# Will this change to a Trainium2 kernel pass its check?

The kernel runs 3 model parts in a row (internlm, longf, tinymoe) on the 8 cores of one Trainium2 chip. It is written with Tile and Bass and kept as a source tree under src/, which a build step joins into one file. The check builds it, runs it in the instruction-level simulator with the race detector on, and compares the outputs with a reference. The source before the change passes.

## The change

~~~diff
--- a/src/longf/near.py
+++ b/src/longf/near.py
@@ -73,7 +73,7 @@
     rows.gather(link, plan.near_out_rows[:], plan.near_rows[:])
 def keep_rows(k, plan, which):
     source, op, name = ((plan.near_rows, ALU.mult, "g_m"), (plan.own_out, ALU.add, "b_m"))[which]
-    spread = half_tiles(k, "spread", NEAR_OWN)
+    spread = [k.sums.take("spread", [NEAR_OWN, HALF], F32) for _ in range(2)]
     wide_chain(k, spread, [(k.consts.row(ROW_NORMS + NORMS.index(name), ROWS, NEAR_OWN), plan.rows[:])], True, True)
     for half, bank in zip(HALVES, spread):
         k.nc.vector.tensor_tensor(plan.own_out[:, half], source[:, half], bank[:], op)
--- a/src/score.py
+++ b/src/score.py
@@ -80,16 +80,16 @@
     near_attend(0), mix(4), near_attend(1), near(0), warm(2), near_attend(2), near_attend(3),
     flip_rows(), weigh2(0), mark(2), load_small(), load_lift(0, 1, after=2), load_lift(1, after=2), near_out(4),
     near(1), far_out(3), near(2), far_out(2), near(3), near(4), near(5), near(6),
-    weigh2(1), merge_gains(), flip2(3), project2(3),
-    near(7), near(8), mark_sent(3), load_lower(0, after=3), load_lift(2), flip_heads2(3), far_out(4), far_out(0), near_out(0), load_own(),
+    weigh2(1), far_out(4), merge_gains(), far_out(0),
+    near(7), near_out(0), near(8), mark_sent(3), flip2(3), project2(3), load_lower(0, after=3), load_lift(2), flip_heads2(3), load_own(),
 )
 TINYMOE = (
     flip3(), keep3(), far_out(1), links(1), weigh2(2), lift(0, 0), flip_weights2(0), lift(0, 1), mix2(0), flip_weights2(1), weigh2(3),
     lift(0, 2), mix2(1), flip_weights2(2), lift(0, 3), mix2(2), flip_weights2(3), lift(1, 0), mix2(3), own(0), load_lower(1), load_lift(3),
-    load_lower(2), scales(), send_far(), lift(1, 1), lift(1, 2), factors(), gate(0), lift(1, 3), gate(1), near(9),
-    spread_norm(0), spread_norm(1), near(10), lower(0), lift(2, 0), lift(2, 1), own(1), lift(2, 2), lift(2, 3), own(2), mark_sent(6),
-    load_lift(4, after=6), load_lower(3), load_lower(4), gate(2), lower(1), expert(3), own_lift(0), own_lift(1), own_lift(2),
+    load_lower(2), load_lift(4), scales(), send_far(), near(9), lift(1, 1), lift(1, 2), near(10), factors(), gate(0), lift(1, 3), gate(1),
+    spread_norm(0), spread_norm(1), lower(0), lift(2, 0), lift(2, 1), own(1), lift(2, 2), lift(2, 3), own(2), mark_sent(6),
+    load_lower(3, after=6), load_lower(4), gate(2), lower(1), expert(3), own_lift(0), own_lift(1), own_lift(2),
     own_lower(0), own_lower(1), own(3), own_lower(2), own_lower(3), own(4),
-    store_near(1, 2, 3, 4), store_far(), expert(4), lower(4), finish(0), own(5), own(6), finish(1), finish(2),
+    store_near(1, 2, 3, 4), store_far(), expert(4), lower(4), finish(0), own(5), own(6), wake(8), finish(1), finish(2),
 )
 
--- a/src/tinymoe/output.py
+++ b/src/tinymoe/output.py
@@ -19,7 +19,13 @@
     for c, total in enumerate(plan.totals):
         columns = slice(c * BANK_COLUMNS, (c + 1) * BANK_COLUMNS)
         k.nc.tensor.matmul(total[:], lhsT=owners, rhs=plan.parts[:, columns], start=False, stop=True, skip_group_check=True)
-        copy(k.nc, ("act", "dve", "act")[c], mine[:, columns], total[:])
+        if c < len(plan.totals) - 1:
+            copy(k.nc, ("act", "dve")[c], mine[:, columns], total[:])
+            continue
+        half = BANK_COLUMNS // 2
+        for n, engine in enumerate(("act", "dve")):
+            some = slice(n * half, (n + 1) * half)
+            copy(k.nc, engine, mine[:, columns][:, some], total[:, some])
     plan.landed = link.to_first([plan.y_all[:]], [(lambda rank: plan.y_all[rank * OWN : (rank + 1) * OWN, :], mine)])
 def store(k, plan):
     k.nc.sync.dma_start(out=k.outs[2][:, :], in_=plan.y_all[:])
~~~

## Review

The diff reorders steps in src/score.py, moves the "spread" tiles of keep_rows from half_tiles to k.sums.take, and splits the last copy in output.py. This look reads src/score.py from line 1 to line 80: where do the step names and wake come from?

~~~text
$ cat -n src/score.py | sed -n '1,80p'
1	from typing import NamedTuple
2	class Step(NamedTuple):
3	    name: str
4	    numbers: tuple
5	    after: int | None
6	def step(name):
7	    return lambda *numbers, after=None: Step(name, numbers, after)
8	stats = step("stats")
9	flip = step("flip")
10	spread_gain = step("spread_gain")
11	scale = step("scale")
12	load_w_o = step("load_w_o")
13	project = step("project")
14	turn = step("turn")
15	flip_heads = step("flip_heads")
16	weigh = step("weigh")
17	flip_weights = step("flip_weights")
18	mix = step("mix")
19	begin_weights = step("begin_weights")
20	end_weights = step("end_weights")
21	near_out = step("near_out")
22	far_out = step("far_out")
23	send_far = step("send_far")
24	store_near = step("store_near")
25	store_far = step("store_far")
26	late_consts = step("late_consts")
27	near_consts = step("near_consts")
28	flip2 = step("flip2")
29	project2 = step("project2")
30	flip_heads2 = step("flip_heads2")
31	links = step("links")
32	load_own = step("load_own")
33	weigh2 = step("weigh2")
34	flip_weights2 = step("flip_weights2")
35	mix2 = step("mix2")
36	near_attend = step("near_attend")
37	near = step("near")
38	own = step("own")
39	own_lift = step("own_lift")
40	own_lower = step("own_lower")
41	spread_norm = step("spread_norm")
42	mark = step("mark")
43	mark_sent = step("mark_sent")
44	hold_sends = step("hold_sends")
45	wake = step("wake")
46	warm = step("warm")
47	load_heads = step("load_heads")
48	load_biases = step("load_biases")
49	load_rows = step("load_rows")
50	load_small = step("load_small")
51	flip_rows = step("flip_rows")
52	scales = step("scales")
53	merge_gains = step("merge_gains")
54	keep3 = step("keep3")
55	flip3 = step("flip3")
56	factors = step("factors")
57	lift = step("lift")
58	gate = step("gate")
59	lower = step("lower")
60	expert = step("expert")
61	finish = step("finish")
62	load_lift = step("load_lift")
63	load_lower = step("load_lower")
64	INTERNLM = (
65	    spread_gain(), wake(20), scale(0), flip(0), stats(0), load_biases(), load_rows(),
66	    project(0, 0), project(0, 1), scale(1), flip(1), stats(1), scale(2), project(0, 2), project(0, 3), turn(0), load_w_o(), stats(2),
67	    load_heads(), project(1, 0), project(1, 1), flip(2), project(1, 2), scale(3), flip_heads(0), weigh(0), project(1, 3),
68	    turn(1), stats(3),
69	    project(2, 0), project(2, 1), flip_heads(1), flip_weights(0), flip(3), weigh(1), mix(0), project(2, 2), scale(4),
70	    project(2, 3), turn(2), stats(4), late_consts(),
71	    project(3, 0), flip_heads(2), flip_weights(1), project(3, 1), mix(1), weigh(2), flip(4), project(3, 2), project(3, 3),
72	    turn(3), flip_weights(2), project(4, 0), flip_heads(3), mix(2), weigh(3), project(4, 1), project(4, 2), project(4, 3),
73	    flip_weights(3), turn(4), mix(3), near_out(1), flip_heads(4), begin_weights(4), near_out(2), end_weights(4), near_out(3),
74	)
75	CROSSING = (
76	    links(0), near_consts(), flip2(0), project2(0), flip2(1), flip_heads2(0), project2(1), flip2(2), mark(1),
77	    load_lift(0, 0, after=1), flip_heads2(1), project2(2), flip_weights(4), flip_heads2(2),
78	)
79	LONGF = (
80	    near_attend(0), mix(4), near_attend(1), near(0), warm(2), near_attend(2), near_attend(3),
~~~

src/score.py lists steps as data; wake, mark_sent and load_lift take numbers and an optional after, and wake(20) already stands second in INTERNLM, after spread_gain(). Those lines do not show what runs them. This grep, following those names, asks where in src/ wake, mark_sent, hold_sends, after and the k.sums pool are handled.

~~~text
$ grep -rnE 'wake|mark_sent|hold_sends|\.after|sums|half_tiles|"spread"|TINYMOE|marks' src
src/tinymoe/tokens.py:32:    total = k.sums.take("squares", [TOKENS, 1], F32)
src/tinymoe/tokens.py:43:    root = k.sums.take("root", [P, TOKENS], F32)
src/tinymoe/tokens.py:46:    factor = k.sums.take("factor", [P, EXPERTS, TOKENS], F32)
src/tinymoe/experts.py:11:def lift(k, plan, x, quarter, sums):
src/tinymoe/experts.py:14:        sums += lift_banks(k, 1)
src/tinymoe/experts.py:15:    lift_matrix(k, plan, (plan.gate, plan.up)[which][x], sums[which], (2 * half, 2 * half + 1))
src/tinymoe/experts.py:16:def gate(k, plan, x, sums):
src/tinymoe/experts.py:20:    nc.vector.tensor_tensor(gated[:], sums[0][:], plan.root[:].unsqueeze(1).to_broadcast(wide), ALU.mult)
src/tinymoe/experts.py:22:    nc.vector.tensor_tensor(lifted[:], sums[1][:], plan.factor[:, x, :].unsqueeze(1).to_broadcast(wide), ALU.mult)
src/tinymoe/experts.py:25:def lower(k, plan, x, hidden, sums):
src/tinymoe/experts.py:26:    for c, bank in enumerate(sums):
src/tinymoe/output.py:5:def partial(k, plan, sums):
src/tinymoe/output.py:6:    for c, bank in enumerate(sums):
src/tinymoe/pipeline.py:10:    def step(self, k, plan, x, before, sums):
src/tinymoe/pipeline.py:19:            (self.lowered, 1): [plan.down[x - 1], before, *sums, plan.hT],
src/tinymoe/pipeline.py:24:            lower(k, plan, x - 1, before, sums).then_inc(self.lowered, 1)
src/score.py:43:mark_sent = step("mark_sent")
src/score.py:44:hold_sends = step("hold_sends")
src/score.py:45:wake = step("wake")
src/score.py:65:    spread_gain(), wake(20), scale(0), flip(0), stats(0), load_biases(), load_rows(),
src/score.py:84:    near(7), near(8), mark_sent(3), load_lower(0, after=3), load_lift(2), flip_heads2(3), far_out(4), far_out(0), near_out(0), load_own(),
src/score.py:86:TINYMOE = (
src/score.py:90:    spread_norm(0), spread_norm(1), near(10), lower(0), lift(2, 0), lift(2, 1), own(1), lift(2, 2), lift(2, 3), own(2), mark_sent(6),
src/schedule.py:42:            self.mark = step.after
src/schedule.py:91:            lambda: near.norm_sums(k, self.link, p),
src/schedule.py:111:            "mark": lambda n: k.marks.pass_by(k.nc.tensor, n),
src/schedule.py:112:            "mark_sent": lambda n: k.marks.pass_by(k.nc.gpsimd, n),
src/schedule.py:113:            "hold_sends": lambda n: k.marks.hold_sends(n),
src/schedule.py:115:            "wake": lambda n: keep_warm(k.nc, k.flips.take("warm", [P, P], F32)[:], k.consts.ident[:], n),
src/schedule.py:139:        sums, hidden = {}, {}
src/schedule.py:142:                experts3.lift(k, p, x, quarter, sums.setdefault(x, []))
src/schedule.py:144:            hidden[x] = experts3.gate(k, p, x, sums[x])
src/schedule.py:147:            hidden[x] = pipeline.step(k, p, x, hidden[x - 1], self.sums)
src/schedule.py:150:                self.sums = experts3.output_banks(k)
src/schedule.py:151:            experts3.lower(k, p, x, hidden[x], self.sums)
src/schedule.py:153:            lambda: (output3.partial(k, p, self.sums), output3.scatter(self.link, p), output3.residual(k, p, self.two.own_out)),
src/schedule.py:181:        for steps in (score.INTERNLM, score.CROSSING, score.LONGF, score.TINYMOE):
src/internlm/attention.py:37:    out = (k.sums if i == TILES - 1 else k.mixes).take("mix", [HEAD, QUERIES, P], F32)
src/common/stream.py:11:    def __init__(self, tc, marks, ring=12, soft=5):
src/common/stream.py:12:        self.tc, self.nc, self.marks, self.count = tc, tc.nc, marks, 0
(61 lines in all)
~~~

The grep shows src/schedule.py dispatching wake to keep_warm on k.flips.take("warm"), mark_sent to k.marks.pass_by on gpsimd, with the steps run at line 181. It did not show where step.after is spent. This look, from those lines, asks which functions the moved near, far_out, near_out and load steps call.

~~~text
$ cat -n src/schedule.py | sed -n '30,109p'
30	class Schedule:
31	    def __init__(self, k):
32	        self.k = k
33	        self.one, self.two, self.three = Plan1(k), Plan2(k), Plan3(k)
34	        self.links = ExitStack()
35	        self.link = self.mark = None
36	        self.steps = self.internlm() | self.longf() | self.tinymoe()
37	    def connect(self, outs, sends, stream=None, spare=0):
38	        self.links.close()
39	        self.link = self.links.enter_context(exchange(self.k.tc, outs, sends, stream, spare))
40	    def play(self, steps):
41	        for step in steps:
42	            self.mark = step.after
43	            self.steps[step.name](*step.numbers)
44	    def load(self, loads):
45	        self.k.stream.load(loads, self.mark)
46	    def begin(self):
47	        self.load(loads1.first_loads(self.k, self.one))
48	        self.core, self.pool_core = self.k.nc.sync.partition_id(), self.k.nc.gpsimd.partition_id()
49	        self.connect([t[:] for t in self.one.mix_all[:-1] + [self.one.y_near[i] for i in (1, 2, 3)]], 2 * TILES1 - 3, spare=LATER_SENDS)
50	    def internlm(self):
51	        k, p = self.k, self.one
52	        return {
53	            "load_w_o": lambda: self.load(loads1.output_loads(k, p, self.pool_core)),
54	            "stats": lambda i: tokens1.statistics(k, p, i, self.pool_core),
55	            "flip": lambda i: tokens1.flip_tokens(k, p, i),
56	            "spread_gain": lambda: tokens1.spread_gain(k, p),
57	            "scale": lambda i: tokens1.scale_tokens(k, p, i),
58	            "project": lambda i, q: qkv1.project(k, p, i, range(q * QUARTER, (q + 1) * QUARTER)),
59	            "turn": lambda i: qkv1.turn_heads(k, p, i),
60	            "flip_heads": lambda i: qkv1.flip_heads(k, p, i),
61	            "weigh": lambda i: attention1.weigh(k, p, i),
62	            "begin_weights": lambda i: attention1.begin_weights(k, p, i),
63	            "end_weights": lambda i: attention1.end_weights(k, p, i),
64	            "flip_weights": lambda i: attention1.flip_weights(k, p, i),
65	            "mix": lambda i: attention1.mix_values(k, self.link, p, i),
66	            "near_out": lambda i: output1.project_near(k, self.link, p, i),
67	            "far_out": lambda i: output1.project_far(k, p, i),
68	            "send_far": lambda: output1.send_far(self.link, p),
69	            "store_near": lambda *tiles: output1.store_near(k, p, tiles),
70	            "store_far": lambda: output1.store_far(k, self.link, p),
71	        }
72	    def longf(self):
73	        k, p = self.k, self.two
74	        def near_links():
75	            arrivals = (p.near_mix_all, p.near_parts, p.near_out_rows, self.one.mix_all[-1], self.one.y_near[4])
76	            self.connect([t[:] for t in arrivals], 5, "near")
77	        def last_links():
78	            arrivals = (p.mix_all, p.midT_all, *p.parts, self.three.parts, self.three.y_all)
79	            self.connect([*(t[:] for t in arrivals), self.one.far[:, :, :]], 8, "last")
80	        group = attention2.near_group()
81	        tile = attention2.tile_group
82	        near_steps = (
83	            lambda: near.begin_projection(k, p, self.one),
84	            lambda: near.end_projection(k, p),
85	            lambda: near.norm_mid(k, p),
86	            lambda: near.flip_mid(k, p),
87	            lambda: near.lift(k, p),
88	            lambda: near.begin_lower(k, p),
89	            lambda: near.lower(k, self.link, p),
90	            lambda: near.sum_parts(k, p),
91	            lambda: near.norm_sums(k, self.link, p),
92	            lambda: near.keep_rows(k, p, 0),
93	            lambda: near.keep_rows(k, p, 1),
94	        )
95	        near_attention = (
96	            lambda: attention2.score_heads(k, p, group),
97	            lambda: attention2.soften(k, p, group),
98	            lambda: attention2.flip_weights(k, p, group),
99	            lambda: (attention2.mix_values(k, p, group, p.near_mix[:]), attention2.gather_near(self.link, p)),
100	        )
101	        own_steps = (
102	            lambda: attention2.scatter_own(self.link, p),
103	            lambda: own.project(k, p),
104	            lambda: own.gather_mid(k, self.link, p),
105	            lambda: own.scatter_parts(self.link, p, 0),
106	            lambda: own.scatter_parts(self.link, p, 1),
107	            lambda: own.finish(k, p),
108	            lambda: own.send(self.link, p),
109	        )
~~~

The look leaves the remaining step tables of src/schedule.py open from line 110 on, where wake, lower, gate, finish and partial are bound. This look, from the same lines, asks how those bindings use k.flips, self.sums and the marks, and what surrounds the run at line 181.

~~~text
$ cat -n src/schedule.py | sed -n '110,189p'
110	        return {
111	            "mark": lambda n: k.marks.pass_by(k.nc.tensor, n),
112	            "mark_sent": lambda n: k.marks.pass_by(k.nc.gpsimd, n),
113	            "hold_sends": lambda n: k.marks.hold_sends(n),
114	            "late_consts": lambda: k.consts.late(),
115	            "wake": lambda n: keep_warm(k.nc, k.flips.take("warm", [P, P], F32)[:], k.consts.ident[:], n),
116	            "warm": lambda n, bank=0: keep_warm(k.nc, k.arena.psum("warm", [P, 512], F32, bank)[:], p.w_o[:, 0, 0:512], 2 * n),
117	            "near_consts": lambda: near.constants(k, p),
118	            "flip_rows": lambda: params2.flip_rows(k, p),
119	            "spread_norm": lambda n: own.spread_norm(k, p, n),
120	            "flip2": lambda j: tokens2.flip_tokens(k, p, self.one, j),
121	            "project2": lambda j: qkv2.project(k, p, j),
122	            "flip_heads2": lambda j: qkv2.flip_heads(k, p, j),
123	            "links": lambda n: (near_links, last_links)[n](),
124	            "load_heads": lambda: self.load(loads2.head_loads(k, p, self.pool_core)),
125	            "load_biases": lambda: self.load(loads2.bias_loads(k, p, self.core)),
126	            "load_rows": lambda: self.load(loads2.row_loads(k, p)),
127	            "load_own": lambda: loads2.load_own_rows(k, p, self.one),
128	            "weigh2": lambda j: attention2.weigh(k, p, tile(j)),
129	            "flip_weights2": lambda j: attention2.flip_weights(k, p, tile(j)),
130	            "mix2": lambda j: attention2.mix_values(k, p, tile(j), attention2.owned(p, j)),
131	            "near_attend": lambda n: near_attention[n](),
132	            "near": lambda n: near_steps[n](),
133	            "own": lambda n: own_steps[n](),
134	            "own_lift": lambda f: own.lift(k, p, f),
135	            "own_lower": lambda j: [own.lower(k, p, j, h) for h in range(2)],
136	        }
137	    def tinymoe(self):
138	        k, p = self.k, self.three
139	        sums, hidden = {}, {}
140	        def lift(x, *quarters):
141	            for quarter in quarters or range(4):
142	                experts3.lift(k, p, x, quarter, sums.setdefault(x, []))
143	        def gate(x):
144	            hidden[x] = experts3.gate(k, p, x, sums[x])
145	        pipeline = Pipeline(k.tc)
146	        def step(x):
147	            hidden[x] = pipeline.step(k, p, x, hidden[x - 1], self.sums)
148	        def lower(x):
149	            if x == 0:
150	                self.sums = experts3.output_banks(k)
151	            experts3.lower(k, p, x, hidden[x], self.sums)
152	        last_steps = (
153	            lambda: (output3.partial(k, p, self.sums), output3.scatter(self.link, p), output3.residual(k, p, self.two.own_out)),
154	            lambda: output3.finish(k, self.link, p, self.two.near_owners[:]),
155	            lambda: self.link.collect(
156	                [self.two.landed, p.landed],
157	                lambda: (own.store_output(k, self.two), output3.store(k, p)),
158	                ENGINE.SP,
159	                ENGINE.Activation,
160	            ),
161	        )
162	        return {
163	            "load_small": lambda: self.load(loads3.small_loads(k, p)),
164	            "load_lift": lambda x, *which: self.load(loads3.lift_loads(k, p, x, which or (0, 1))),
165	            "load_lower": lambda x: self.load(loads3.lower_loads(k, p, x)),
166	            "merge_gains": lambda: tokens3.merge_gains(k, p, self.two),
167	            "flip3": lambda: tokens3.flip_tokens(k, p, self.two),
168	            "keep3": lambda: tokens3.keep_tokens(k, p, self.two),
169	            "scales": lambda: tokens3.scales(k, p),
170	            "factors": lambda: tokens3.factors(k, p),
171	            "lift": lift,
172	            "gate": gate,
173	            "lower": lower,
174	            "expert": step,
175	            "finish": lambda n: last_steps[n](),
176	        }
177	def run(tc, ins, outs, stack):
178	    with tc.manual_schedule():
179	        s = Schedule(Program(tc, ins, outs, stack))
180	        s.begin()
181	        for steps in (score.INTERNLM, score.CROSSING, score.LONGF, score.TINYMOE):
182	            s.play(steps)
183	        s.links.close()
~~~

The bindings show wake drawing a fresh "warm" tile from k.flips, self.sums set from output_banks and handed to lower and partial, and line 182 playing the step tuples in order; loads go to k.stream with the mark. Program(tc, ins, outs, stack) at src/schedule.py line 179 holds the pools. Where is that class, and where are the pools and flips, sums, marks defined?

~~~text
$ cat -n src/common/program.py | sed -n '1,60p'
1	from src.common.arena import END, SMALL, Area, Arena, Banks
2	from src.common.consts import Consts
3	from src.common.order import Marks
4	from src.common.stream import Stream
5	CONSTANTS_END = SMALL + 1312
6	class Program:
7	    def __init__(self, tc, ins, outs, stack):
8	        self.tc, self.nc, self.ins, self.outs = tc, tc.nc, ins, outs
9	        self.arena = Arena(tc, stack)
10	        self.consts = Consts(self.nc, Area(self.arena, SMALL, CONSTANTS_END))
11	        self.marks = Marks(tc)
12	        self.stream = Stream(tc, self.marks)
13	        self.flips = Banks(self.arena, [0, 1])
14	        self.spread = Banks(self.arena, [2, 3, 4, 5])
15	        self.pairs = Banks(self.arena, [2, 3])
16	        self.wide = Banks(self.arena, [2, 3, 4, 5], width=2)
17	        self.turns = Banks(self.arena, [5, 4])
18	        self.mixes = Banks(self.arena, [5])
19	        self.heads = Banks(self.arena, [6, 7])
20	        self.outputs = Banks(self.arena, [7])
21	        self.far = Banks(self.arena, [6, 7])
22	        self.near = Banks(self.arena, [2, 3])
23	        self.scores = Banks(self.arena, [4, 5, 0, 1, 4, 5, 4, 5, 4, 5])
24	        self.sums = Banks(self.arena, [6, 7])
25	        self.lifts = Banks(self.arena, [2, 3, 4, 5])
26	        self.lone = Banks(self.arena, [0])
27	        self.own = Banks(self.arena, [0, 4, 5])
28	    def area(self, start=CONSTANTS_END, end=END):
29	        return Area(self.arena, start, end)
~~~

Program imports Arena, Banks from common/arena and Marks, Stream from common/order and common/stream; k.sums is Banks on 6 and 7, k.flips on 0 and 1, k.far also on 6 and 7. This look, from those imports, asks how Banks.take rotates.

~~~text
$ cat -n src/common/arena.py | sed -n '1,80p'
1	from math import prod
2	from src.common.types import BYTES
3	SLOT = 36_864
4	A, B, C, D = (n * SLOT for n in range(4))
5	SMALL = 4 * SLOT
6	END = 212_800
7	BANK = 2048
8	PHASES = ("load", "attn1", "proj1", "attn2", "crit2", "ffn2", "moe", "moe2", "out")
9	def size_of(shape, dtype):
10	    return -(-prod(shape[1:]) * BYTES[dtype] // 32) * 32
11	class Arena:
12	    def __init__(self, tc, stack):
13	        self.pool = stack.enter_context(tc.sbuf_pool(name="arena", bufs=1))
14	        self.banks = stack.enter_context(tc.psum_pool(name="banks", bufs=1))
15	        self.spots = []
16	        self.count = 0
17	    def fresh(self, name):
18	        self.count += 1
19	        return f"{name}_{self.count}"
20	    def claim(self, name, at, size, life):
21	        first, last = (PHASES.index(x) for x in (life.split("-") * 2)[:2])
22	        assert at % 32 == 0 and at + size <= END, (name, at, size)
23	        for other, lo, hi, since, until in self.spots:
24	            clash = at < hi and lo < at + size and first <= until and since <= last
25	            assert not clash, f"{name} and {other} share bytes"
26	        self.spots.append((name, at, at + size, first, last))
27	    def put(self, name, shape, dtype, at):
28	        label = self.fresh(name)
29	        return self.pool.tile(list(shape), dtype, name=label, tag=label, offset=at)
30	    def sbuf(self, name, shape, dtype, at, life):
31	        self.claim(name, at, size_of(shape, dtype), life)
32	        return self.put(name, shape, dtype, at)
33	    def psum(self, name, shape, dtype, bank):
34	        assert bank + -(-prod(shape[1:]) * BYTES[dtype] // BANK) <= 8, name
35	        label = self.fresh(name)
36	        return self.banks.tile(list(shape), dtype, name=label, tag=label, offset=bank * BANK)
37	class Area:
38	    def __init__(self, arena, start, end):
39	        self.arena, self.at, self.end = arena, start, end
40	    def _room(self, name, shape, dtype, count=1):
41	        at = self.at
42	        self.at += size_of(shape, dtype) * count
43	        assert self.at <= self.end, f"{name} ends at {self.at}, past {self.end}"
44	        return at
45	    def take(self, name, shape, dtype, life):
46	        return self.arena.sbuf(name, shape, dtype, self._room(name, shape, dtype), life)
47	    def ring(self, name, shape, dtype, count, life):
48	        return Ring(self.arena, name, shape, dtype, self._room(name, shape, dtype, count), count, life)
49	class Banks:
50	    def __init__(self, arena, banks, width=1):
51	        self.arena, self.places, self.turn = arena, banks[::width], 0
52	    def take(self, name, shape, dtype):
53	        bank = self.places[self.turn % len(self.places)]
54	        self.turn += 1
55	        return self.arena.psum(name, shape, dtype, bank)
56	class Ring:
57	    def __init__(self, arena, name, shape, dtype, at, count, life):
58	        self.arena, self.name, self.shape, self.dtype, self.at, self.count, self.turn = arena, name, list(shape), dtype, at, count, 0
59	        self.size = size_of(shape, dtype)
60	        arena.claim(name, at, self.size * count, life)
61	    def take(self):
62	        at = self.at + self.size * (self.turn % self.count)
63	        self.turn += 1
64	        return self.arena.put(self.name, self.shape, self.dtype, at)
~~~

The pools of src/common/program.py share banks: sums and far on 6 and 7, flips and scores on 0 and 1. That file did not show who draws from them. Following k.sums.take, this look asks for every take and psum placement in src/ plus the helpers half_tiles, lift_banks, output_banks, keep_warm and copy.

~~~text
$ grep -rnE '\.take\(|\.psum\(|def (half_tiles|lift_banks|output_banks|keep_warm|copy|wide_chain|pass_by|tiles)\b|BANK_COLUMNS =|half_tiles\(' src
src/tinymoe/tokens.py:19:        bank = k.flips.take("flip", [P, SOURCE_STEPS // 2, TOKENS], BF16)
src/tinymoe/tokens.py:32:    total = k.sums.take("squares", [TOKENS, 1], F32)
src/tinymoe/tokens.py:43:    root = k.sums.take("root", [P, TOKENS], F32)
src/tinymoe/tokens.py:46:    factor = k.sums.take("factor", [P, EXPERTS, TOKENS], F32)
src/tinymoe/experts.py:5:def lift_banks(k, count=2):
src/tinymoe/experts.py:6:    return [k.lifts.take("lift", [P, HIDDEN_STEPS, TOKENS], F32) for _ in range(count)]
src/tinymoe/experts.py:18:    gated, lifted, hidden = plan.gated.take(), plan.lifted.take(), plan.hidden.take()
src/tinymoe/experts.py:32:def output_banks(k):
src/tinymoe/experts.py:33:    return [k.arena.psum("down3", [TOKENS, BANK_COLUMNS], F32, bank) for bank in (1, 6, 7)][: WIDTH // BANK_COLUMNS]
src/tinymoe/config.py:9:BANK_COLUMNS = 512
src/tinymoe/output.py:11:    plan.totals = [k.arena.psum("total3", [OWN, BANK_COLUMNS], F32, bank) for bank in (1, 6, 7)]
src/tinymoe/plan.py:22:        self.hT = s.take("hT", [P, STEPS, TOKENS], BF16, "moe-moe2")
src/tinymoe/plan.py:25:        self.root = s.take("root3", [P, TOKENS], F32, "moe-moe2")
src/tinymoe/plan.py:26:        self.factor = s.take("factor", [P, EXPERTS, TOKENS], F32, "moe-moe2")
src/tinymoe/plan.py:29:        self.scale = d.take("scale3", [TOKENS, 1], F32, "moe")
src/tinymoe/plan.py:30:        self.high = d.take("high", [TOKENS, 1], BF16, "moe")
src/tinymoe/plan.py:31:        self.low = d.take("low", [TOKENS, 1], F32, "moe")
src/tinymoe/plan.py:32:        self.scales = d.take("scales", [TOKENS, 2, TOKENS], BF16, "moe")
src/tinymoe/plan.py:33:        self.yT = d.take("yT", [P, source, TOKENS], BF16, "moe-moe2")
src/tinymoe/plan.py:34:        self.squares = d.take("squares", [P, source, TOKENS], BF16, "moe")
src/tinymoe/plan.py:37:        self.gain_raw = s.take("gain3", [P, STEPS // 2, 2], BF16, "attn2-moe2")
src/tinymoe/plan.py:38:        self.merged = s.take("merged", [P, 2, STEPS], F32, "attn2-moe2")
src/tinymoe/plan.py:39:        self.gates = s.take("gates", [TOKENS, EXPERTS], BF16, "attn2-moe2")
src/tinymoe/plan.py:41:        self.parts = s.take("parts3", [TOKENS, WIDTH], BF16, "ffn2-out")
src/tinymoe/plan.py:42:        self.y_all = s.take("y3_all", [TOKENS, WIDTH], BF16, "ffn2-out")
src/tinymoe/pipeline.py:12:        banks, gated, lifted, hidden = lift_banks(k), plan.gated.take(), plan.lifted.take(), plan.hidden.take()
src/schedule.py:115:            "wake": lambda n: keep_warm(k.nc, k.flips.take("warm", [P, P], F32)[:], k.consts.ident[:], n),
src/schedule.py:116:            "warm": lambda n, bank=0: keep_warm(k.nc, k.arena.psum("warm", [P, 512], F32, bank)[:], p.w_o[:, 0, 0:512], 2 * n),
src/internlm/tokens.py:15:        columns, bank = slice(n * size, (n + 1) * size), k.spread.take("gain", [P, size], F32)
src/internlm/tokens.py:19:    plan.scaled[i] = plan.xg.take()
src/internlm/tokens.py:23:    mean_square(k.nc, plan.mean_square[:, one], plan.x[i][:], WIDTH, plan.junk.take()[:])
src/internlm/tokens.py:28:    xT = plan.flipped[i] = plan.xT.take()
src/internlm/tokens.py:31:        bank = k.flips.take("flip", [P, HALF, P], BF16)
src/internlm/output.py:7:    out = banks.take("proj", [P, x.shape[-1]], F32)
src/internlm/output.py:20:    y = plan.y.take()
src/internlm/plan.py:19:        self.w_near = s.take("w_near", [P, CORES, QUERIES, NEAR_COLUMNS], BF16, "load-proj1")
src/internlm/plan.py:20:        self.w_far = s.take("w_far", [P, CORES, QUERIES, FAR_COLUMNS], BF16, "load-proj1")
src/internlm/plan.py:23:        self.x_near = s.take("x_near", [P, TILES, NEAR_COLUMNS], BF16, "load-proj1")
src/internlm/plan.py:24:        self.x_far = s.take("x_far", [P, TILES, FAR_COLUMNS], BF16, "load-proj1")
src/internlm/plan.py:36:            [s.take(name, [P, len(part), HEAD // 2], BF16, "load-attn1") for name in ("cos", "sin")] for part in ANGLE_PARTS
(126 lines in all)
~~~

Banks.take in src/common/arena.py lines 52-55 rotates by a turn count and arena.psum at 33-36 places a fresh label at an offset; the take list was cut. total3 and down3 both name banks 1, 6, 7, and wake's flips can land on 0 or 1. When is total3 filled relative to wake in src/tinymoe/output.py?

~~~text
$ cat -n src/tinymoe/output.py | sed -n '1,40p'
1	from src.common import rows
2	from src.common.evac import copy
3	from src.common.types import F32
4	from src.tinymoe.config import BANK_COLUMNS, OWN, SOURCE_WIDTH, WIDTH
5	def partial(k, plan, sums):
6	    for c, bank in enumerate(sums):
7	        copy(k.nc, "act", plan.part[:, c * BANK_COLUMNS : (c + 1) * BANK_COLUMNS], bank[:])
8	def scatter(link, plan):
9	    rows.scatter(link, plan.parts[:], plan.part[:])
10	def residual(k, plan, rows):
11	    plan.totals = [k.arena.psum("total3", [OWN, BANK_COLUMNS], F32, bank) for bank in (1, 6, 7)]
12	    for at in range(0, WIDTH, BANK_COLUMNS // 2):
13	        c, n = divmod(at, BANK_COLUMNS)
14	        source = rows[:, at % SOURCE_WIDTH : at % SOURCE_WIDTH + BANK_COLUMNS // 2]
15	        out = plan.totals[c][:, n : n + BANK_COLUMNS // 2]
16	        k.nc.tensor.matmul(out, lhsT=k.consts.ident[0:OWN, 0:OWN], rhs=source, start=n == 0, stop=False, skip_group_check=True)
17	def finish(k, link, plan, owners):
18	    mine = plan.y_all[0:OWN, :]
19	    for c, total in enumerate(plan.totals):
20	        columns = slice(c * BANK_COLUMNS, (c + 1) * BANK_COLUMNS)
21	        k.nc.tensor.matmul(total[:], lhsT=owners, rhs=plan.parts[:, columns], start=False, stop=True, skip_group_check=True)
22	        copy(k.nc, ("act", "dve", "act")[c], mine[:, columns], total[:])
23	    plan.landed = link.to_first([plan.y_all[:]], [(lambda rank: plan.y_all[rank * OWN : (rank + 1) * OWN, :], mine)])
24	def store(k, plan):
25	    k.nc.sync.dma_start(out=k.outs[2][:, :], in_=plan.y_all[:])
~~~

The take list stopped before longf, so the turn count that places wake's tile was not shown. Following the flips, sums and half_tiles names from the diff and from common/program.py, this look asks which lines draw from those pools and which loops and constants fix how often.

~~~text
$ grep -rnE 'k\.flips|k\.sums|k\.far\b|k\.own\b|half_tiles|half_banks|def flip|def keep_rows|def keep_warm|def copy\b|^(HALF|STEPS|SOURCE_STEPS|HALVES|TILES|FLIPS)\b.*=|for .*(HALF|STEPS|//|flip)' src
src/tinymoe/tokens.py:7:SOURCE_STEPS = SOURCE_WIDTH // P
src/tinymoe/tokens.py:8:ORDER = [n + at for n in range(SOURCE_STEPS) for at in range(0, STEPS, SOURCE_STEPS)]
src/tinymoe/tokens.py:13:        for at in range(0, STEPS, SOURCE_STEPS):
src/tinymoe/tokens.py:16:def flip_tokens(k, plan, before):
src/tinymoe/tokens.py:19:        bank = k.flips.take("flip", [P, SOURCE_STEPS // 2, TOKENS], BF16)
src/tinymoe/tokens.py:20:        flip(k.nc, bank, [before.near_out_rows[:, pair_columns(n)] for n in range(b, SOURCE_STEPS, 2)], k.consts.ident)
src/tinymoe/tokens.py:26:    for n in range(SOURCE_STEPS):
src/tinymoe/tokens.py:32:    total = k.sums.take("squares", [TOKENS, 1], F32)
src/tinymoe/tokens.py:33:    chain(nc, total[:], [(plan.squares[:, n, :], k.consts.one[:]) for n in range(SOURCE_STEPS)])
src/tinymoe/tokens.py:43:    root = k.sums.take("root", [P, TOKENS], F32)
src/tinymoe/tokens.py:46:    factor = k.sums.take("factor", [P, EXPERTS, TOKENS], F32)
src/tinymoe/experts.py:27:        for f in range(HIDDEN_STEPS):
src/tinymoe/experts.py:33:    return [k.arena.psum("down3", [TOKENS, BANK_COLUMNS], F32, bank) for bank in (1, 6, 7)][: WIDTH // BANK_COLUMNS]
src/tinymoe/config.py:6:STEPS = WIDTH // 128
src/tinymoe/output.py:12:    for at in range(0, WIDTH, BANK_COLUMNS // 2):
src/schedule.py:115:            "wake": lambda n: keep_warm(k.nc, k.flips.take("warm", [P, P], F32)[:], k.consts.ident[:], n),
src/internlm/tokens.py:7:HALF = STEPS // 2
src/internlm/tokens.py:27:def flip_tokens(k, plan, i):
src/internlm/tokens.py:31:        bank = k.flips.take("flip", [P, HALF, P], BF16)
src/internlm/tokens.py:32:        flip(k.nc, bank, [blocks[:, half * HALF + s, :] for s in range(HALF)], k.consts.ident)
src/internlm/config.py:3:TILES = TOKENS // 128
src/internlm/config.py:8:STEPS = WIDTH // 128
src/internlm/output.py:24:    out = project_columns(k, k.far, plan, i, plan.w_far, plan.x_far[:, i, :])
src/internlm/attention.py:27:def flip_weights(k, plan, i):
src/internlm/attention.py:37:    out = (k.sums if i == TILES - 1 else k.mixes).take("mix", [HEAD, QUERIES, P], F32)
src/internlm/qkv.py:11:        for tile in plan.w[s // size]:
src/internlm/qkv.py:33:def flip_heads(k, plan, i):
src/internlm/qkv.py:34:    bank = k.flips.take("flip", [P, TURNED, P], BF16)
src/common/evac.py:2:def copy(nc, engine, out, src):
src/common/consts.py:4:TILES = 4
src/common/pe.py:8:def flip(nc, out, blocks, ident):
src/common/pe.py:13:def keep_warm(nc, out, rows, count):
src/longf/params.py:7:def flip_rows(k, plan):
src/longf/params.py:8:    bank = k.flips.take("flip", [P, BLOCKS, 8], BF16)
src/longf/params.py:9:    blocks = [slice(at, at + P) for at in range(0, WIDTH, P)] + [pair_columns(n) for n in range(STEPS)]
src/longf/tokens.py:7:def flip_tokens(k, plan, before, j):
src/longf/tokens.py:9:    bank = k.flips.take("flip", [P, STEPS, P], BF16)
src/longf/config.py:3:TILES = TOKENS // 128
src/longf/config.py:7:STEPS = WIDTH // 128
src/longf/config.py:13:HALF = WIDTH // 2
(69 lines in all)
~~~

Lines 11-16 of src/tinymoe/output.py fill total3 in banks 1, 6, 7 during finish(0), and finish(1) accumulates with start=False after wake(8); the flips list again stopped inside longf. Which remaining lines draw from k.flips, and which loops multiply them, so that wake's bank, 0 or 1, can be counted?

~~~text
$ grep -rnE 'flips\.take|flips[^_.(]|for (half|b) in|def half_tiles|k\.near\b|range\(2\)|^(WIDTH|TOKENS)\b' src
src/tinymoe/tokens.py:10:    for which in range(2):
src/tinymoe/tokens.py:18:    for b in range(2):
src/tinymoe/tokens.py:19:        bank = k.flips.take("flip", [P, SOURCE_STEPS // 2, TOKENS], BF16)
src/tinymoe/tokens.py:23:        gain, bias = (plan.merged[:, which, n : n + 1] for which in range(2))
src/tinymoe/tokens.py:42:    both = [plan.scales[:, n, :] for n in range(2)]
src/tinymoe/config.py:1:TOKENS = 96
src/tinymoe/config.py:2:WIDTH = 1536
src/schedule.py:115:            "wake": lambda n: keep_warm(k.nc, k.flips.take("warm", [P, P], F32)[:], k.consts.ident[:], n),
src/schedule.py:135:            "own_lower": lambda j: [own.lower(k, p, j, h) for h in range(2)],
src/internlm/tokens.py:31:        bank = k.flips.take("flip", [P, HALF, P], BF16)
src/internlm/config.py:1:TOKENS = 640
src/internlm/config.py:2:WIDTH = 2048
src/internlm/qkv.py:28:    for half in range(2):
src/internlm/qkv.py:34:    bank = k.flips.take("flip", [P, TURNED, P], BF16)
src/common/program.py:13:        self.flips = Banks(self.arena, [0, 1])
src/longf/params.py:8:    bank = k.flips.take("flip", [P, BLOCKS, 8], BF16)
src/longf/tokens.py:9:    bank = k.flips.take("flip", [P, STEPS, P], BF16)
src/longf/config.py:1:TOKENS = 512
src/longf/config.py:2:WIDTH = 768
src/longf/near.py:20:def half_tiles(k, name, count=NEAR):
src/longf/near.py:21:    return [k.near.take(name, [count, HALF], F32) for _ in range(2)]
src/longf/near.py:35:    standardize(k.nc, [out[:, half] for half in HALVES], halves, scratch[:, 12:14], EPS, scratch[:, 14:17], k.consts.half[:count, :])
src/longf/near.py:41:        bank = k.flips.take("flip", [P, STEPS // 2, NEAR], BF16)
src/longf/plan.py:37:        self.picks = [s.take("pick", [P, NEAR], BF16, "attn2-crit2") for _ in range(2)]
src/longf/own.py:29:        for h in range(2):
src/longf/own.py:43:    for h in range(2):
src/longf/own.py:65:    for h in range(2):
src/longf/own.py:67:        for b in range(BLOCKS):
src/longf/attention.py:44:        bank = k.flips.take("flip", [P, len(group.keys), group.count], BF16)
src/longf/loads.py:32:            for h in range(2):
src/longf/qkv.py:12:    bank = k.flips.take("flip", [P, 2, P], BF16)
src/longf/qkv.py:13:    flip(k.nc, bank, [plan.qkv[:, j, n * WIDE : (n + 1) * WIDE] for n in range(2)], k.consts.ident)
~~~

The list gives the flips draws: common/program.py line 13 rotates 0 and 1, tinymoe/tokens.py draws twice per flip3, longf/near.py line 41 and longf/attention.py line 44 draw inside bodies not yet shown. keep_rows took k.near pairs through half_tiles. How many draws do the loops around near.py 41 and attention.py 44 make?

~~~text
$ grep -rnE '^ +for .*:$|flips\.take|def (flip|score|soften|weigh|tile_group|near_group)' src/longf
src/longf/params.py:7:def flip_rows(k, plan):
src/longf/params.py:8:    bank = k.flips.take("flip", [P, BLOCKS, 8], BF16)
src/longf/params.py:10:    for n, columns in enumerate(blocks):
src/longf/tokens.py:7:def flip_tokens(k, plan, before, j):
src/longf/tokens.py:9:    bank = k.flips.take("flip", [P, STEPS, P], BF16)
src/longf/near.py:13:    for n, pick in enumerate(plan.picks):
src/longf/near.py:23:    for h in halves:
src/longf/near.py:39:def flip_mid(k, plan):
src/longf/near.py:40:    for h, engine in enumerate(("act", "dve")):
src/longf/near.py:41:        bank = k.flips.take("flip", [P, STEPS // 2, NEAR], BF16)
src/longf/near.py:43:        for n in range(STEPS // 2):
src/longf/near.py:51:    for f in range(HIDDEN_STEPS):
src/longf/near.py:58:    for s in range(STEPS):
src/longf/near.py:64:    for h, engine in enumerate(("act", "dve")):
src/longf/near.py:78:    for half, bank in zip(HALVES, spread):
src/longf/own.py:28:    for n, (lhsT, w) in enumerate(pairs):
src/longf/own.py:29:        for h in range(2):
src/longf/own.py:36:    for s in range(STEPS):
src/longf/own.py:43:    for h in range(2):
src/longf/own.py:65:    for h in range(2):
src/longf/own.py:67:        for b in range(BLOCKS):
src/longf/own.py:72:        for n, (lhsT, rhs) in enumerate(pairs):
src/longf/own.py:75:    for out, op, n in ((plan.wide[:], ALU.mult, 0), (rows_of(plan, 0), ALU.add, 1)):
src/longf/own.py:81:    for h, queue in enumerate((k.nc.scalar, k.nc.sync)):
src/longf/own.py:82:        for j in range(TILES):
src/longf/attention.py:12:def near_group():
src/longf/attention.py:14:def tile_group(j):
src/longf/attention.py:21:def score(k, plan, group, h):
src/longf/attention.py:28:    for last, (at, mask) in enumerate(adds, 1):
src/longf/attention.py:32:def score_heads(k, plan, group):
src/longf/attention.py:34:def soften(k, plan, group):
src/longf/attention.py:38:def weigh(k, plan, group):
src/longf/attention.py:41:def flip_weights(k, plan, group):
src/longf/attention.py:43:    for h, engine in enumerate(("dve", "act")):
src/longf/attention.py:44:        bank = k.flips.take("flip", [P, len(group.keys), group.count], BF16)
src/longf/attention.py:52:    for h in range(HEADS):
src/longf/loads.py:12:    for n, name in enumerate("qkv"):
src/longf/loads.py:18:    for n, name in enumerate("qkv"):
src/longf/loads.py:21:    for row, name in ((ROW_O, "b_o"), (ROW_DOWN, "b_down"), *((ROW_NORMS + n, name) for n, name in enumerate(NORMS))):
src/longf/loads.py:25:    for name in ("w_o", "w_up", "w_down"):
(45 lines in all)
~~~

Both loops run over the two engines "act" and "dve", so attention.py and near.py draw two a call; single draws before wake(8) are wake 1, flip_heads 5, flip2 4, flip_heads2 4, flip_rows 1, sum 15, odd, likely bank 1 under total3. What do the docs say of a tile placed over one still to be used?

~~~text
$ grep -rnE 'overlap|released|deadlock|stale|cycle of|offset=|still (in use|live)|old tile' docs
(library or docs, not printed)
~~~

The docs grep pointed to docs/trainium-docs/programming-models/02-tile.md line 29, where tile takes an offset and refers to a section on offsets, and did not show what follows when the older tile is used again. What result does the check give for wake(8) between finish(0) and finish(1)?

## Verdict

1. The change moves far_out, near_out, near(9), near(10) and load steps, puts the keep_rows tiles into k.sums, splits the last copy in output.py, and adds wake(8) between finish(0) and finish(1).
2. Heaviest risk: output.py 10-16 allocates total3 in banks 1, 6, 7 and starts its sums in finish(0); line 21 continues them with start=False in finish(1). Before, no wake step stood between them in score.py.
3. schedule.py 115 takes wake's tile from k.flips, which alternates banks 0 and 1 (program.py 13, arena.py 52-55). Earlier draws: single ones are wake 1, flip_heads 5, flip2 4, flip_heads2 4, flip_rows 1, together 15. near.py 40-41, attention.py 43-44 and tinymoe/tokens.py 18-19 draw in pairs; internlm/tokens.py 31-32 likely does too. The turn is odd, so the bank is 1.
4. The new tile therefore lies on totals[0] while that is live. Its first write likely waits for the release of total3, whose last matmul and copy come later in the manual order, behind the wake matmuls on the tensor engine: a cycle. Should Tile not hold the slot so, a bad read would follow; that rule was not read.
5. Open, weighed lower: load_lift(4) without its mark, and the far, near_out and link order. The two spread draws a call leave the turn of sums even, but their overlap with far on banks 6 and 7 was not closed. The split copy covers both halves of 512 columns.

Forecast: deadlock.

## The check

~~~text
tile_stack_internlm_longf_tinymoe.py: 40 modules, 1530 lines
E   concourse.bass_interp.DeadlockException: Deadlock detected!
E   Tile warm_363_4111 (needed by I-4112, InstMatmult from src/common/pe.py:15) is waiting for a slot of tag 'warm_363' (without tag= or offset=, a tile's tag is its name) of pool 'banks' (bufs=1); live tiles on the bytes of that tag's free slots: total3_358_3940.
E   If tiles on the same bytes must be live at the same time, give one of them other bytes, for example with offset= or a larger ring window.
Core 0 deadlocked waiting for tile slot warm_363_4111 (space=PSUM, bytes=262144, tag=Some("warm_363_banks_100")) in I-4112
(cores stuck: [0]; every core's waits and its program are in check.log)
1 failed
~~~

## Finding the cause

The message answers: warm_363 waits for bytes held by total3_358, so wake(8) did fall on bank 1. A wake on another bank needs one free between finish(0) and finish(1). From k.own on 0, 4, 5 and k.lone on 0 in common/program.py, which tiles does src/longf/own.py hold, and does any outlast own(6)?

~~~text
$ cat -n src/longf/own.py | sed -n '14,92p'
14	    ROWS,
15	    ROWS_A_TILE,
16	    STEPS,
17	    TILES,
18	    TOKENS,
19	    WORKERS,
20	)
21	from src.longf.params import norm_of, up_bias
22	BLOCKS = HALF // P
23	LAST = ("g_m", "b_m")
24	def project(k, plan):
25	    out = k.lone.take("out2", [P, HALF], F32)
26	    k.nc.tensor.matmul(out[:], lhsT=k.consts.ident[:], rhs=plan.x_own[:], start=True, stop=False, skip_group_check=True)
27	    pairs = [(k.consts.row(ROW_O, ROWS, OWN), plan.rows[:]), *((plan.mix_all[:, r, :], plan.w_o[:, r, :]) for r in range(WORKERS))]
28	    for n, (lhsT, w) in enumerate(pairs):
29	        for h in range(2):
30	            columns, last = w[:, h * HALF : (h + 1) * HALF], n == len(pairs) - 1
31	            k.nc.tensor.matmul(out[h * OWN : (h + 1) * OWN, :], lhsT=lhsT, rhs=columns, start=False, stop=last, skip_group_check=True)
32	    standardize_pairs(k.nc, plan.wide[:], out[:], EPS, plan.scratch.take(), k.consts.half[:])
33	def gather_mid(k, link, plan):
34	    bank = k.lone.take("flip", [P, BLOCKS, P], BF16)
35	    flip(k.nc, bank, cut(plan.wide[:]), k.consts.ident)
36	    for s in range(STEPS):
37	        h, b = divmod(s, BLOCKS)
38	        gain, bias = norm_of(plan, "a", s)
39	        scale_and_shift(k.nc, ("dve", "act")[h], plan.midT[:, s, :], bank[:, b, h * OWN : (h + 1) * OWN], gain, bias)
40	    link.gather(plan.midT_all[:], plan.midT[:], "R p s t -> S p R s t")
41	def spread_norm(k, plan, n):
42	    out = k.sums.take("spread", [P, HALF], F32)
43	    for h in range(2):
44	        row = k.consts.row(ROW_NORMS + NORMS.index(LAST[n]), ROWS, OWN)
45	        chain(k.nc, out[h * OWN : (h + 1) * OWN, :], [(row, plan.rows[:, h * HALF : (h + 1) * HALF])])
46	    copy(k.nc, "act", plan.norms[:, n, :], out[:])
47	def lift(k, plan, f):
48	    bank = k.own.take("hidden2", [P, TOKENS], F32)
49	    chain(k.nc, bank[:], [(plan.w_up[:, s, f * P : (f + 1) * P], plan.midT_all[:, :, s, :]) for s in range(STEPS)])
50	    out = plan.hidden[:, f, :].rearrange("p (j r t) -> p r j t", j=TILES, r=CORES)
51	    tokens = bank[:].rearrange("p (r j t) -> p r j t", j=TILES, r=CORES)
52	    k.nc.scalar.activation(out, tokens, FN.Gelu_apprx_tanh, bias=up_bias(plan, f))
53	def lower(k, plan, j, h):
54	    bank = k.own.take("down2", [P, HALF], F32)
55	    tokens, columns = slice(j * P, (j + 1) * P), slice(h * HALF, (h + 1) * HALF)
56	    chain(k.nc, bank[:], [(plan.hidden[:, f, tokens], plan.w_down[:, f, columns]) for f in range(HIDDEN_STEPS)])
57	    copy(k.nc, ("act", "dve")[h], plan.part[:, j, columns], bank[:])
58	def scatter_parts(link, plan, n):
59	    tiles = slice(2 * n, 2 * n + 2)
60	    link.scatter(plan.parts[n][:], plan.part[:, tiles, :], "R (S t) j c -> S (R t) j c", t=ROWS_A_TILE)
61	def rows_of(plan, rank):
62	    return plan.midT_all[:, rank].rearrange("p s t -> p (s t)")
63	def finish(k, plan):
64	    bank = k.lone.take("rows", [P, HALF], F32)
65	    for h in range(2):
66	        rows, columns = bank[h * OWN : (h + 1) * OWN, :], slice(h * HALF, (h + 1) * HALF)
67	        for b in range(BLOCKS):
68	            pair = (plan.midT[:, h * BLOCKS + b, :], k.consts.ident[:])
69	            k.nc.tensor.matmul(rows[:, b * P : (b + 1) * P], lhsT=pair[0], rhs=pair[1], start=b == 0, stop=False, skip_group_check=True)
70	        parts = [(k.consts.owners(j), plan.parts[j // 2][:, j % 2, columns]) for j in range(TILES)]
71	        pairs = [(k.consts.row(ROW_DOWN, ROWS, OWN), plan.rows[:, columns]), *parts]
72	        for n, (lhsT, rhs) in enumerate(pairs):
73	            k.nc.tensor.matmul(rows, lhsT=lhsT, rhs=rhs, start=False, stop=n == len(pairs) - 1, skip_group_check=True)
74	    standardize_pairs(k.nc, plan.wide[:], bank[:], EPS, plan.scratch.take(), k.consts.half[:])
75	    for out, op, n in ((plan.wide[:], ALU.mult, 0), (rows_of(plan, 0), ALU.add, 1)):
76	        k.nc.vector.tensor_tensor(out, plan.wide[:], plan.norms[:, n, :], op)
77	def send(link, plan):
78	    plan.landed = link.to_first([plan.midT_all[:]], [(lambda rank: plan.midT_all[:, rank], plan.midT_all[:, 0])])
79	def store_output(k, plan):
80	    tiles = k.outs[1][:, :].rearrange("(j r t) (h c) -> h j t r c", j=TILES, t=ROWS_A_TILE, h=2)
81	    for h, queue in enumerate((k.nc.scalar, k.nc.sync)):
82	        for j in range(TILES):
83	            at = h * OWN + j * ROWS_A_TILE
84	            mine = slice(at, at + ROWS_A_TILE)
85	            queue.dma_start(out=tiles[h, j], in_=plan.midT_all[mine].rearrange("p r s t -> p r (s t)"))
~~~

The scheduler message names src/common/pe.py line 15 and tag warm_363; the earlier lists did not show who draws on bank 0 late in the kernel. Following k.lone, k.own and k.lifts from common/program.py, which lines take them, and do pipeline or expert tiles lie on bank 0?

~~~text
$ grep -rnE 'k\.lone|k\.own|k\.lifts|arena\.psum\(|k\.scores|k\.wide' src
src/tinymoe/experts.py:6:    return [k.lifts.take("lift", [P, HIDDEN_STEPS, TOKENS], F32) for _ in range(count)]
src/tinymoe/experts.py:33:    return [k.arena.psum("down3", [TOKENS, BANK_COLUMNS], F32, bank) for bank in (1, 6, 7)][: WIDTH // BANK_COLUMNS]
src/tinymoe/output.py:11:    plan.totals = [k.arena.psum("total3", [OWN, BANK_COLUMNS], F32, bank) for bank in (1, 6, 7)]
src/schedule.py:116:            "warm": lambda n, bank=0: keep_warm(k.nc, k.arena.psum("warm", [P, 512], F32, bank)[:], p.w_o[:, 0, 0:512], 2 * n),
src/internlm/attention.py:8:    ring = k.pairs if i < BANK_TILES else k.wide
src/common/arena.py:55:        return self.arena.psum(name, shape, dtype, bank)
src/longf/own.py:25:    out = k.lone.take("out2", [P, HALF], F32)
src/longf/own.py:34:    bank = k.lone.take("flip", [P, BLOCKS, P], BF16)
src/longf/own.py:48:    bank = k.own.take("hidden2", [P, TOKENS], F32)
src/longf/own.py:54:    bank = k.own.take("down2", [P, HALF], F32)
src/longf/own.py:64:    bank = k.lone.take("rows", [P, HALF], F32)
src/longf/attention.py:23:    out = k.scores.take("score2", [group.count, width], F32)
~~~

Following the tag warm_363 from the message, does check.log name any other tile or wait that is stuck besides total3_358 at the same point?

~~~text
$ grep -rnE 'warm_363|total3_358|live tiles on' check.log
818:Core 0 deadlocked waiting for tile slot warm_363_4111 (space=PSUM, bytes=262144, tag=Some("warm_363_banks_100")) in instruction I-4112
2830:E   Tile warm_363_4111 (needed by I-4112, InstMatmult from src/common/pe.py:15) is waiting for a slot of tag 'warm_363' (without tag= or offset=, a tile's tag is its name) of pool 'banks' (bufs=1); live tiles on the bytes of that tag's free slots: total3_358_3940.
~~~

check.log names total3_358 as the live tile under warm_363 and no other tile. The own.py lines show bank 0 last taken as rows at line 64 and read at line 74, in own(5), ahead of wake; the list shows no later taker there. Does wake(8) on bank 0 let the kernel pass?

The message names warm_363, needed by the matmul of src/common/pe.py line 15, waiting for bytes on which total3_358 is live. finish(0) allocates total3 in banks 1, 6 and 7 (src/tinymoe/output.py lines 10-16), and finish(1) still reads totals[0]. The change put wake(8) between them in src/score.py. src/schedule.py line 115 draws its tile from k.flips, which alternates banks 0 and 1; that draw came at an odd turn, so on bank 1. The wake matmul waits for the release of total3_358, whose last uses stand behind it. Bank 0 holds no tile with uses left: the last tile there, rows, is read in own(5) at src/longf/own.py line 74, ahead of wake. wake(8) gets that bank explicitly; wake(20) keeps its draw, so the other flips stay where they were.

~~~diff
--- a/src/schedule.py
+++ b/src/schedule.py
@@ -112,7 +112,12 @@
             "mark_sent": lambda n: k.marks.pass_by(k.nc.gpsimd, n),
             "hold_sends": lambda n: k.marks.hold_sends(n),
             "late_consts": lambda: k.consts.late(),
-            "wake": lambda n: keep_warm(k.nc, k.flips.take("warm", [P, P], F32)[:], k.consts.ident[:], n),
+            "wake": lambda n, bank=None: keep_warm(
+                k.nc,
+                (k.flips.take("warm", [P, P], F32) if bank is None else k.arena.psum("warm", [P, P], F32, bank))[:],
+                k.consts.ident[:],
+                n,
+            ),
             "warm": lambda n, bank=0: keep_warm(k.nc, k.arena.psum("warm", [P, 512], F32, bank)[:], p.w_o[:, 0, 0:512], 2 * n),
             "near_consts": lambda: near.constants(k, p),
             "flip_rows": lambda: params2.flip_rows(k, p),
--- a/src/score.py
+++ b/src/score.py
@@ -90,6 +90,6 @@
     spread_norm(0), spread_norm(1), lower(0), lift(2, 0), lift(2, 1), own(1), lift(2, 2), lift(2, 3), own(2), mark_sent(6),
     load_lower(3, after=6), load_lower(4), gate(2), lower(1), expert(3), own_lift(0), own_lift(1), own_lift(2),
     own_lower(0), own_lower(1), own(3), own_lower(2), own_lower(3), own(4),
-    store_near(1, 2, 3, 4), store_far(), expert(4), lower(4), finish(0), own(5), own(6), wake(8), finish(1), finish(2),
+    store_near(1, 2, 3, 4), store_far(), expert(4), lower(4), finish(0), own(5), own(6), wake(8, 0), finish(1), finish(2),
 )
 
~~~

The build likely schedules the wake matmuls behind the read of rows in bank 0 and meets no cycle, total3 keeps its residual, and the check likely passes. The moved load_lift(4) and the order of the far and near_out steps remain less certain.

~~~text
tile_stack_internlm_longf_tinymoe.py: 40 modules, 1535 lines
Relative error of output 0 in the simulator: 3.708e-03
Relative error of output 1 in the simulator: 6.815e-03
Relative error of output 2 in the simulator: 7.846e-03
1 passed
~~~

The fix was run again with one part left out at a time (lines of the changed kernel):
- src/schedule.py:115: needed; without it: E   TypeError: schedule__Schedule.longf.<locals>.<lambda>() takes 1 positional argument but 2 were given
- src/score.py:93: needed; without it: E   concourse.bass_interp.DeadlockException: Deadlock detected!

## Why

In src/score.py the change put wake(8) between finish(0) and finish(1). src/schedule.py line 115 drew its tile from k.flips, which alternates banks 0 and 1, and the draw fell on bank 1. There the first total3 tile, allocated in finish(0) by src/tinymoe/output.py line 11, was still to be accumulated and copied in finish(1), played after wake(8). Tile's scheduler stopped at the build: warm_363 was waiting for bytes on which total3_358 was live. With wake(8, 0) the check passed; with only the src/score.py edit left out, a deadlock came back. In these runs a warm tile on the bank of a live total3 tile between finish(0) and finish(1) deadlocked the build, while the source with no wake there and the version with that tile on bank 0 both passed.

Read before the verdict: src/score.py:1-80, src/schedule.py:30-109, src/schedule.py:110-189, src/common/program.py:1-60, src/common/arena.py:1-80, src/tinymoe/output.py:1-40.
